# Will this change to a Trainium2 kernel pass its check?

The kernel runs 3 model parts in a row (pythia1b, helium, granmoe) on the 8 cores of one Trainium2 chip. It is written with Tile and Bass and kept as a source tree under src/, which a build step joins into one file. The check builds it, runs it in the instruction-level simulator with the race detector on, and compares the outputs with a reference. The source before the change passes.

## The change

~~~diff
--- a/src/common/exchange.py
+++ b/src/common/exchange.py
@@ -53,9 +53,9 @@
     return Mark(k.ports[name].arrived, k.ports[name].total, None)
 def sent(k, name):
     return Mark(k.ports[name].sent, k.ports[name].own, None)
-def signal(k, name, *after):
+def signal(k, name, buffers, *after):
     port = _open(k, name, after)
-    inst = k.pool.remote_sem_update_broadcast(port.arrived, port.sent)
+    inst = k.pool.remote_sem_update_broadcast(port.arrived, port.sent, release=[k.a[buffer] for buffer in buffers.split()])
     port.total = inst.ins.remote_sem_inc()
 def scatter(k, name, send, recv, *after):
     _send(k, name, recv, send, after, rearrange="R p S t -> S p R t")
--- a/src/granmoe/body.py
+++ b/src/granmoe/body.py
@@ -7,7 +7,7 @@
 from src.helium import finish as h_finish
 def decode(k):
     k.act.preload_act_table_set("natural_log_exp_and_others")
-    lane_1 = h_body.down_lane(k, 1, ("dve", "act", "act", "act", "dve", "act", "dve", "act"))
+    lane_1 = h_body.down_lane(k, 1, ("act",))
     lane_0 = h_finish.fold_on_dve(k, 0)
     squared = project.inputs(k, 6)
     take(lane_1, 2)
--- a/src/granmoe/prepare.py
+++ b/src/granmoe/prepare.py
@@ -46,6 +46,7 @@
         k.hold(on, *k.stream.marks("v_stage"))
         by_lane = k.a["v_past"][:, lane].rearrange("p (b e) -> p b e", b=SEQS)
         k.values_made += (k.done(engine, copy(by_lane[:, seqs], source[:, lane, seqs])),)
+        yield
 def _turned(k, w, outs):
     by_cos, by_sin = (k.a["f_tmp"][:, n, :].rearrange("p (d h e) -> p d h e", d=TILES, h=2) for n in range(2))
     k.hold(k.dve, k.now("dve"))
@@ -72,8 +73,8 @@
     k.hold(k.dve, k.loaded["g_wv"])
     yield from _gained(k, k.a["g_wv"], (k.a["f_v"], k.a["f_v"]))
 def cross_output(k):
-    k.hold(k.dve, k.loaded["g_wo"])
     for q in range(4):
         here, there = slice(32 * q, 32 * q + 32), slice(32 * (q ^ 2), 32 * (q ^ 2) + 32)
         k.output_crossed = k.done("dve", k.dve.tensor_copy(k.a["g_wo"][here, 1, :], k.a["g_wo"][there, 0, :]))
+        yield
 
--- a/src/granmoe/project.py
+++ b/src/granmoe/project.py
@@ -9,9 +9,10 @@
     k.pool.memset(k.a["g_x"], 0.0)
     k.cleared = k.settle("pool", k.pool.memset(k.a["g_mix"], 0.0))
 def keep_residual(k):
+    k.hold(k.pool, arrival(k, "y"))
     for j in range(2):
-        k.hold(k.pool, arrival(k, f"y{j}"))
-        k.kept[j] = k.done("pool", k.pool.tensor_copy(k.a["y_last"][:, j], k.a[f"recv_y{j}"][:, 0:4, HALF - SEQS :]))
+        last = k.a["recv_y"][:, 0:4, (j + 1) * HALF - SEQS : (j + 1) * HALF]
+        k.kept = k.done("pool", k.pool.tensor_copy(k.a["y_last"][:, j], last))
 def inputs(k, bank):
     k.bank(bank)
     out = k.a.f32(bank, P, TILES * SEQS)
--- a/src/helium/body.py
+++ b/src/helium/body.py
@@ -1,5 +1,7 @@
 from src.common import exchange
 from src.common.exchange import arrival, sent
+from src.common.kit import take
+from src.granmoe import prepare
 from src.helium import down, gate_up, norm
 from src.helium.config import HID_TILES
 ROOT_BANK = 1
@@ -12,11 +14,13 @@
         if f == 1:
             norm.root(k, ROOT_BANK)
             k.act.preload_act_table_set("silu_and_others")
-            exchange.signal(k, "read", k.root_summed)
+            exchange.signal(k, "read", "recv_x", k.root_summed)
+    crossed = prepare.cross_output(k)
     for f in range(HID_TILES):
         filled = gate_up.product(k, f, 1)
         gate_up.scale(k, f, filled)
         gate_up.join(k, f)
+        take(crossed, f // 2 % 2)
     k.gate_up_done = k.now("pe")
 def decoded_parts(k):
     k.hold(k.act, sent(k, "part_a"))
--- a/src/helium/gate_up.py
+++ b/src/helium/gate_up.py
@@ -1,6 +1,7 @@
 from src.common.kit import ACT, ALU
 from src.common.shapes import HALF
 from src.helium.config import tile_rows
+from src.helium.norm import of_tile
 BANKS = (0, 2, 3, 4, 5, 6, 7)
 def _weights(k, name, i, lane, f):
     if name == "w_gate":
@@ -19,7 +20,7 @@
             w, loaded = _weights(k, ("w_gate", "h_up")[which], i, lane, f)
             k.hold(k.pe, loaded)
             first, last = lane == i == 0, lane == 1 and i == 7
-            inst = k.pe.matmul(out, w, k.a[f"recv_y{lane}"][:, i, :], start=first and which == 0, stop=last, skip_group_check=True)
+            inst = k.pe.matmul(out, w, of_tile(k, i, lane), start=first and which == 0, stop=last, skip_group_check=True)
     return k.done("pe", inst)
 def scale(k, f, filled):
     rows = tile_rows(f)
--- a/src/helium/norm.py
+++ b/src/helium/norm.py
@@ -5,21 +5,25 @@
 from src.common.shapes import CORES, HALF, P
 from src.helium.config import WIDTH
 from src.pythia1b.plan import GAIN_H
-def scale_input(k, lane):
-    k.hold(k.dve, k.squared[lane], k.kept[lane])
+def squares(k, n):
+    k.hold(k.act, arrival(k, "y"))
+    half = k.a["recv_y"][:, 4 * n : 4 * n + 4].rearrange("p i f -> p (i f)")
+    k.squared = k.done("act", k.act.activation(k.a[f"h_sq{n}"].rearrange("p r t -> p (r t)"), half, ACT.Square))
+def scale_input(k):
+    k.hold(k.dve, k.squared, k.kept)
     for i in range(CORES):
-        y, gain = k.a[f"recv_y{lane}"][:, i, :], k.a["gains"][:, GAIN_H + 2 * i + lane : GAIN_H + 2 * i + lane + 1]
-        k.scaled[lane] = k.done("dve", k.dve.tensor_scalar(y, y, gain, None, ALU.mult))
-def squares(k, lane):
-    k.hold(k.act, arrival(k, f"y{lane}"))
-    k.squared[lane] = k.done("act", k.act.activation(k.a[f"h_sq{lane}"], k.a[f"recv_y{lane}"], ACT.Square))
+        for j in range(2):
+            gain = k.a["gains"][:, GAIN_H + 2 * i + j : GAIN_H + 2 * i + j + 1]
+            k.scaled = k.done("dve", k.dve.tensor_scalar(of_tile(k, i, j), of_tile(k, i, j), gain, None, ALU.mult))
+def of_tile(k, i, lane):
+    return k.a["recv_y"][:, i, lane * HALF : (lane + 1) * HALF]
 def add_squares(k):
-    lane_0, lane_1 = k.a["h_sq0"], k.a["h_sq1"]
-    exact = lane_1.rearrange("p r t -> p (r t)").bitcast(F32).rearrange("p (r t) -> p r t", r=4)
-    k.hold(k.dve, *k.squared)
-    k.settle("dve", k.dve.tensor_tensor(lane_0, lane_0, lane_1, ALU.add))
-    k.settle("dve", k.dve.tensor_tensor(exact, lane_0[:, 0:4], lane_0[:, 4:8], ALU.add))
-    k.square_sums = k.done("dve", k.dve.tensor_tensor(lane_0[:, 0:2], exact[:, 0:2], exact[:, 2:4], ALU.add))
+    half_0, half_1 = k.a["h_sq0"], k.a["h_sq1"]
+    exact = half_1.rearrange("p r t -> p (r t)").bitcast(F32).rearrange("p (r t) -> p r t", r=4)
+    k.hold(k.dve, k.squared)
+    k.settle("dve", k.dve.tensor_tensor(half_0, half_0, half_1, ALU.add))
+    k.settle("dve", k.dve.tensor_tensor(exact, half_0[:, 0:4], half_0[:, 4:8], ALU.add))
+    k.square_sums = k.done("dve", k.dve.tensor_tensor(half_0[:, 0:2], exact[:, 0:2], exact[:, 2:4], ALU.add))
 def root(k, bank):
     k.bank(bank)
     k.hold(k.pe, k.square_sums)
--- a/src/pythia1b/finish.py
+++ b/src/pythia1b/finish.py
@@ -17,16 +17,12 @@
                     out = k.a[to][there, :, at + P * m : at + P * m + QUAD]
                     k.residual_turned = k.done("dve", k.dve.transpose(out, rows[:, m]))
         yield
-def _add(k, half, lane, parts):
-    bias, x = k.a["bias"][:, B_OUT + lane : B_OUT + lane + 1], k.a[f"x_{half}"][:, lane, :]
+def fold(k, half):
+    k.hold(k.dve, arrival(k, f"part_{half}"))
+    take(sum_parts(k, k.a["recv_p"]))
     k.hold(k.dve, k.residual_turned, k.now("dve"))
-    return k.done("dve", k.dve.scalar_tensor_tensor(k.a[f"own_{half}"][:, lane, :], x, bias, parts, ALU.add, ALU.add))
-def fold_b(k, lane):
-    k.hold(k.dve, arrival(k, f"part_b{lane}"))
-    take(sum_parts(k, k.a[f"recv_p{lane}"]))
-    return _add(k, "b", lane, k.a["fold_tmp"][:, 0, :HALF])
-def fold_a(k):
-    k.hold(k.dve, arrival(k, "part_a"))
-    take(sum_parts(k, k.a["recv_pa"]))
-    return [_add(k, "a", j, k.a["fold_tmp"][:, 0, j * HALF : (j + 1) * HALF]) for j in range(2)][-1]
+    for j in range(2):
+        bias, x, parts = k.a["bias"][:, B_OUT + j : B_OUT + j + 1], k.a[f"x_{half}"][:, j, :], k.a["fold_tmp"][:, 0, j * HALF : (j + 1) * HALF]
+        own = k.dve.scalar_tensor_tensor(k.a[f"own_{half}"][:, j, :], x, bias, parts, ALU.add, ALU.add)
+    return k.done("dve", own)
 
--- a/src/pythia1b/plan.py
+++ b/src/pythia1b/plan.py
@@ -26,11 +26,8 @@
     ("x_b", "act", 16896, (P, 2, HALF), BF16, "down_b", "up"),
     ("x_a", "act", 17664, (P, 2, HALF), BF16, "down_b", "decode"),
     ("send_p", "act", 21504, (P, TILES, HALF), BF16, "down_b", "gate_up"),
-    ("recv_p0", "act", 27648, (P, 8, HALF), BF16, "front", "down_a"),
-    ("recv_p1", "act", 30720, (P, 8, HALF), BF16, "front", "down_a"),
-    ("recv_pa", "act", 27648, (P, 8, 2 * HALF), BF16, "gate_up", "decode"),
-    ("recv_y0", "act", 6144, (P, 8, HALF), BF16, "down_b", "gate_up"),
-    ("recv_y1", "act", 9216, (P, 8, HALF), BF16, "down_b", "gate_up"),
+    ("recv_p", "act", 27648, (P, 8, 2 * HALF), BF16, "front", "decode"),
+    ("recv_y", "act", 6144, (P, 8, 2 * HALF), BF16, "down_b", "gate_up"),
     ("own_b", "const", 4096, (P, 2, HALF), BF16, "down_b", "decode"),
     ("own_a", "const", 4864, (P, 2, HALF), BF16, "hdown", "decode"),
     ("fold_tmp", "act", 12288, (P, 2, 2 * HALF), F32, "down_b", "decode"),
--- a/src/pythia1b/second.py
+++ b/src/pythia1b/second.py
@@ -1,5 +1,5 @@
 from src.common import exchange
-from src.common.exchange import arrival, both_lanes, lane_of, row_transfer, sent
+from src.common.exchange import arrival, both_lanes, row_transfer, sent
 from src.common.fold import to_rows
 from src.common.kit import take
 from src.common.shapes import HALF
@@ -17,18 +17,14 @@
     take(prepare.fold_weights(k))
     k.weights_folded = k.now("dve")
 def down(k, half, tiles):
+    if half == "a":
+        k.hold(k.act, sent(k, "part_b"))
     for n, d in enumerate(tiles):
-        if not half:
-            k.hold(k.act, sent(k, f"part_b{d % 2}"))
-        mlp.down_tiles(k, [d], half, slice(0, HALF), 4 + n % 4, k.a["send_p"][:, d : d + 1, :])
+        mlp.down_tiles(k, [d], "ab".index(half), slice(0, HALF), 4 + n % 4, k.a["send_p"][:, d : d + 1, :])
         yield
     k.parts_kept, k.down_done = k.now("act"), k.now("pe")
-def down_half_b(k):
-    for lane in range(2):
-        take(down(k, 1, range(lane, 16, 2)))
-        exchange.scatter(k, f"part_b{lane}", lane_of(k.a["send_p"], lane), k.a[f"recv_p{lane}"], k.parts_kept)
-def send_half_a(k):
-    exchange.scatter(k, "part_a", both_lanes(k.a["send_p"]), k.a["recv_pa"], k.parts_kept, arrival(k, "y1"))
+def send_parts(k, half, *after):
+    exchange.scatter(k, f"part_{half}", both_lanes(k.a["send_p"]), k.a["recv_p"], k.parts_kept, *after)
 def turn_keys(k):
     transposed = [prepare.transpose_keys(k, group, bank) for group, bank in enumerate(KEY_BANKS)]
     k.hold(k.dve, k.weights_folded)
@@ -36,10 +32,9 @@
     for group, bank in enumerate(KEY_BANKS):
         prepare.keep_keys(k, group, bank, transposed[group], ("dve", "act")[group % 2])
     k.keys_made = (k.now("dve"), k.now("act"))
-def gather_half_b(k, lane):
-    folded = finish.fold_b(k, lane)
-    exchange.gather(k, f"y{lane}", k.a["own_b"][:, lane, :], k.a[f"recv_y{lane}"], folded, arrival(k, f"part_b{lane}"), k.keys_read)
-    return folded
+def gather_half_b(k):
+    k.folded_b = finish.fold(k, "b")
+    exchange.gather(k, "y", k.a["own_b"].rearrange("p j t -> p (j t)"), k.a["recv_y"], k.folded_b, arrival(k, "part_b"), k.keys_read)
 def turn_rows(k, half, *ready):
     halves = [(slice(96 * n, 96 * n + 96), k.a["piece"][:, n, :]) for n in range(2)]
     return to_rows(k, k.a[f"own_{half}"], halves, ROWS_BANK, ("act", "act"), *ready)
--- a/src/schedule.py
+++ b/src/schedule.py
@@ -41,23 +41,21 @@
         exchange.all_sent(k)
     store.decoded(k)
 def finish_first(k, section):
-    section.finish("recv_y0", k.scaled[0])
+    section.finish("recv_y", k.scaled)
     section.finish_loads("w_gate")
-    finish_banks(k, section, 0)
-    section.finish("recv_y1", k.scaled[1])
-    finish_banks(k, section, *range(1, 8))
+    finish_banks(k, section, *range(8))
     section.finish("h_sq0", k.square_sums)
     section.finish_loads("h_up_lo h_up_hi h_down v_stage g_wo")
     section.finish("x w_v w_q w_k h_a h_m w_up", k.up_done)
     section.finish("w_o w_down hid_a hid_b mix_t", k.down_done)
     section.finish("send_p", k.parts_kept)
-    section.finish("recv_p0 recv_p1 fold_tmp own_b", k.folded_b)
+    section.finish("recv_p fold_tmp own_b", k.folded_b)
     section.finish("x_own x_a x_b", k.residual_turned)
     section.finish("piece rows_b", k.pieces_b[-1])
     section.finish("k_past", k.keys_read)
     section.finish("keys_t", k.keys_repeated)
     section.finish("f_q f_k f_v", k.weights_folded)
-    section.finish("y_last", k.kept[1])
+    section.finish("y_last", k.kept)
     section.finish("g_x g_mix", k.cleared)
     section.finish("rows_2", k.small["biases"].now())
     section.finish_others(k.up_done)
@@ -65,7 +63,8 @@
     section.finish("h_hid h_root h_tmp0 h_tmp1", k.joined[-1])
     section.finish("h_down recv_x", k.now("pe"))
     finish_banks(k, section, 2, 3, 4, 0)
-    section.finish("w_gate h_up_lo h_up_hi recv_y0 recv_y1", k.gate_up_done)
+    section.finish("w_gate h_up_lo h_up_hi recv_y", k.gate_up_done)
+    section.finish("g_wo", k.output_crossed)
     section.finish("h_sq0", k.root_summed)
     section.finish("send_x", k.shared)
     section.finish("send_h", k.now("dve"), k.now("act"))
@@ -83,7 +82,6 @@
         store.rows_landed(k, section, rows)
     out(k)
 def layer_one(k):
-    k.squared, k.kept, k.scaled = ([None] * 2 for _ in range(3))
     for sp_half, act_half in zip(load.prompt(k, 0), load.prompt(k, 1)):
         k.stream.load(k.sp, *sp_half)
         k.stream.load(k.act, *act_half)
@@ -93,46 +91,50 @@
     vectors.load_own(k)
     k.stream.feed(g_load.projections(k) + g_load.keys(k))
     prompt.projections(k, prompt.front(k))
-    k.stream.feed(h_load.gate(k) + h_load.up_low(k), k.k_filled)
+    k.stream.feed(h_load.gate(k), k.k_filled)
     prompt.attention_and_up(k)
     k.hold(k.pool, k.softmax_done)
     project.clear(k)
     second.up_first_half(k, range(2))
     second.prepare_on_dve(k)
-    second.down_half_b(k)
+    take(second.down(k, "b", range(16)))
+    second.send_parts(k, "b")
     second.turn_keys(k)
     second.up_first_half(k, range(2, 8))
-    k.folded_b = [second.gather_half_b(k, lane) for lane in range(2)][-1]
-    k.stream.feed(h_load.up_high(k) + h_load.down(k) + g_load.output(k), k.up_done, arrival(k, "y1"), sent(k, "y1"))
+    second.gather_half_b(k)
+    k.stream.feed(h_load.up_low(k), arrival(k, "y"), sent(k, "y"))
+    k.stream.feed(h_load.up_high(k) + h_load.down(k) + g_load.output(k), k.up_done)
     prepare.repeat_keys(k)
     project.keep_residual(k)
-    half_a = second.down(k, 0, range(16))
-    take(half_a, 8)
+    half_a = second.down(k, "a", range(16))
+    for n in range(2):
+        take(half_a, 2)
+        h_norm.squares(k, n)
+    take(half_a, 2)
     k.pieces_b = second.turn_rows(k, "b", k.folded_b)
-    second.send_rows(k, "b", *k.pieces_b, arrival(k, "y1"))
+    second.send_rows(k, "b", *k.pieces_b, arrival(k, "y"))
     prepare.load_library(k)
-    for lane in range(2):
-        take(half_a, 2)
-        h_norm.squares(k, lane)
     take(half_a)
-    second.send_half_a(k)
+    second.send_parts(k, "a", arrival(k, "y"))
     k.stream.feed(g_load.values(k), k.down_done)
-    h_norm.scale_input(k, 0)
-    h_norm.scale_input(k, 1)
+    h_norm.scale_input(k)
     h_norm.add_squares(k)
 def layer_two(k):
     h_body.gate_and_up(k)
-    exchange.signal(k, "gated", k.gate_up_done)
+    exchange.signal(k, "gated", "recv_h0 recv_h1 rows_h0 rows_h1", k.gate_up_done)
     prepare.clear_parts(k)
     h_body.decoded_parts(k)
     exchange.gather(k, "x", k.a["send_x"], k.a["recv_x"], k.shared, arrival(k, "read"))
 def end_of_layer_two(k):
-    prepare.sort_values(k)
-    folded_a = finish.fold_a(k)
-    take(h_body.down_lane(k, 0, ("act",)))
+    lane_0, sorted_values = h_body.down_lane(k, 0, ("act",)), prepare.sort_values(k)
+    take(sorted_values, 3)
+    folded_a = finish.fold(k, "a")
+    for _ in range(2):
+        take(lane_0, 2)
+        take(sorted_values, 1)
+    take(lane_0)
     h_body.send_lane(k, 0)
     second.rows_a(k, folded_a)
-    prepare.cross_output(k)
 def layer_three(k):
     g_body.decode(k)
     exchange.to_root(k, [g_finish.parts(k)])
~~~

## Review

The change merges recv_y0 and recv_y1 into recv_y, the recv_p tiles into recv_p, and alters several orders. Which waits, ports and semaphores does src/common/exchange.py set for scatter, gather and signal?

~~~text
$ cat -n src/common/exchange.py | sed -n '1,80p'
1	from typing import NamedTuple
2	from concourse.libnrt import PhysicalAddress
3	from concourse.replica_groups import get_dma_mask_from_physical, logical_to_physical_core_id
4	from src.common.order import Mark
5	from src.common.shapes import CORES, OWN
6	NODE_CORES, ALL_ENGINES = 128, 16
7	class Port:
8	    def __init__(self, k, name):
9	        self.arrived, self.sent = (k.tc.alloc_semaphore(f"{kind}_{name}") for kind in ("arrived", "sent"))
10	        self.total, self.own = 0, k.pool.remote_dma_broadcast_local_sem_inc
11	def _open(k, name, after):
12	    port = k.ports[name] = Port(k, name)
13	    k.hold(k.pool, *after)
14	    return port
15	def _send(k, name, out, in_, after, **pattern):
16	    port = _open(k, name, after)
17	    inst = k.pool.remote_dma_broadcast_einops(out, in_, port.arrived, port.sent, **pattern)
18	    port.total = inst.ins.remote_sem_inc()
19	class Job(NamedTuple):
20	    name: str
21	    transfers: list
22	    after: tuple
23	    from_root: bool = True
24	def to_root(k, jobs):
25	    ports = [Port(k, job.name) for job in jobs]
26	    for port, job in zip(ports, jobs):
27	        senders = range(0 if job.from_root else 1, CORES)
28	        port.total, port.own = sum(_engines(r) for r in senders) * len(job.transfers), ALL_ENGINES * len(job.transfers)
29	        k.ports[job.name] = port
30	    for arm in k.pool.switch_core_id(n=NODE_CORES):
31	        rank = arm.logical % CORES
32	        root = PhysicalAddress.from_phys(logical_to_physical_core_id(arm.logical - rank))
33	        mask = get_dma_mask_from_physical(arm.pa.phys, root.phys)
34	        assert mask.bit_count() == _engines(rank)
35	        for port, job in zip(ports, jobs):
36	            for mark in job.after:
37	                k.pool.wait_ge(mark.sem, mark.value)
38	            sent = 0
39	            if rank or job.from_root:
40	                for to, source in job.transfers:
41	                    k.pool.remote_dma(to(rank), source, port.arrived, port.sent, root.pnc, root.rid, mask)
42	                    sent += _engines(rank)
43	            if rank:
44	                k.pool.sem_inc(port.arrived, port.total)
45	            if sent < port.own:
46	                k.pool.sem_inc(port.sent, port.own - sent)
47	def all_sent(k):
48	    for name in k.ports:
49	        k.hold(k.pool, sent(k, name))
50	def _engines(rank):
51	    return ALL_ENGINES if rank < CORES // 2 else 8
52	def arrival(k, name):
53	    return Mark(k.ports[name].arrived, k.ports[name].total, None)
54	def sent(k, name):
55	    return Mark(k.ports[name].sent, k.ports[name].own, None)
56	def signal(k, name, *after):
57	    port = _open(k, name, after)
58	    inst = k.pool.remote_sem_update_broadcast(port.arrived, port.sent)
59	    port.total = inst.ins.remote_sem_inc()
60	def scatter(k, name, send, recv, *after):
61	    _send(k, name, recv, send, after, rearrange="R p S t -> S p R t")
62	def lane_of(ap, lane):
63	    return ap.rearrange("p (i j) t -> p j i t", j=2)[:, lane]
64	def both_lanes(ap):
65	    return ap.rearrange("p (i j) t -> p i (j t)", j=2)
66	def gather(k, name, mine, every, *after):
67	    _send(k, name, every, mine, after, repeat="R p f -> S p R f")
68	def row_transfer(piece, rows):
69	    return lambda rank: rows[:, rank * OWN : (rank + 1) * OWN], piece
~~~

Each exchange opens its own pair of semaphores, and the waits given to signal, scatter, gather and to_root sit on the pool engine ahead of the send or update; all_sent waits there for the sent semaphores and sends nothing. What order of steps do the layer functions in the second half of src/schedule.py give, before the change?

~~~text
$ cat -n src/schedule.py | sed -n '81,160p'
81	def stored(k, rows, out):
82	    with k.open(rows) as section:
83	        store.rows_landed(k, section, rows)
84	    out(k)
85	def layer_one(k):
86	    k.squared, k.kept, k.scaled = ([None] * 2 for _ in range(3))
87	    for sp_half, act_half in zip(load.prompt(k, 0), load.prompt(k, 1)):
88	        k.stream.load(k.sp, *sp_half)
89	        k.stream.load(k.act, *act_half)
90	    vectors.load_gains(k)
91	    vectors.load_small(k)
92	    k.stream.feed(load.projections(k) + load.up(k) + load.out(k))
93	    vectors.load_own(k)
94	    k.stream.feed(g_load.projections(k) + g_load.keys(k))
95	    prompt.projections(k, prompt.front(k))
96	    k.stream.feed(h_load.gate(k) + h_load.up_low(k), k.k_filled)
97	    prompt.attention_and_up(k)
98	    k.hold(k.pool, k.softmax_done)
99	    project.clear(k)
100	    second.up_first_half(k, range(2))
101	    second.prepare_on_dve(k)
102	    second.down_half_b(k)
103	    second.turn_keys(k)
104	    second.up_first_half(k, range(2, 8))
105	    k.folded_b = [second.gather_half_b(k, lane) for lane in range(2)][-1]
106	    k.stream.feed(h_load.up_high(k) + h_load.down(k) + g_load.output(k), k.up_done, arrival(k, "y1"), sent(k, "y1"))
107	    prepare.repeat_keys(k)
108	    project.keep_residual(k)
109	    half_a = second.down(k, 0, range(16))
110	    take(half_a, 8)
111	    k.pieces_b = second.turn_rows(k, "b", k.folded_b)
112	    second.send_rows(k, "b", *k.pieces_b, arrival(k, "y1"))
113	    prepare.load_library(k)
114	    for lane in range(2):
115	        take(half_a, 2)
116	        h_norm.squares(k, lane)
117	    take(half_a)
118	    second.send_half_a(k)
119	    k.stream.feed(g_load.values(k), k.down_done)
120	    h_norm.scale_input(k, 0)
121	    h_norm.scale_input(k, 1)
122	    h_norm.add_squares(k)
123	def layer_two(k):
124	    h_body.gate_and_up(k)
125	    exchange.signal(k, "gated", k.gate_up_done)
126	    prepare.clear_parts(k)
127	    h_body.decoded_parts(k)
128	    exchange.gather(k, "x", k.a["send_x"], k.a["recv_x"], k.shared, arrival(k, "read"))
129	def end_of_layer_two(k):
130	    prepare.sort_values(k)
131	    folded_a = finish.fold_a(k)
132	    take(h_body.down_lane(k, 0, ("act",)))
133	    h_body.send_lane(k, 0)
134	    second.rows_a(k, folded_a)
135	    prepare.cross_output(k)
136	def layer_three(k):
137	    g_body.decode(k)
138	    exchange.to_root(k, [g_finish.parts(k)])
139	    g_body.rows(k)
140	    exchange.to_root(k, [from_first_columns(k, f"rows_h{n}", k.pieces_h[n]) for n in range(2)])
141	def from_first_columns(k, rows, *ready):
142	    return exchange.Job(rows, [row_transfer(k.a[rows][:, :OWN], k.a[rows])], ready, from_root=False)
~~~

The port semaphores are allocated per name. Which byte ranges and phase lifetimes does src/pythia1b/plan.py give to the tiles near recv_p and recv_y?

~~~text
$ cat -n src/pythia1b/plan.py | sed -n '1,80p'
1	from src.common.arena import BF16, F32
2	from src.common.shapes import HALF, OWN, P, T, TILES
3	BUFFERS = [
4	    ("x", "w1", 0, (P, 3, 2048), BF16, "front", "front"),
5	    ("w_v", "w1", 12288, (P, 2, 2048), BF16, "front", "qk"),
6	    ("w_q", "w1", 20480, (P, 2, 2048), BF16, "front", "qk"),
7	    ("w_k", "w1", 28672, (P, 2, 2048), BF16, "front", "qk"),
8	    ("h_a", "w1", 36864, (P, TILES, T), BF16, "front", "qk"),
9	    ("h_m", "w1", 49280, (P, TILES, T), BF16, "front", "up"),
10	    ("w_up", "w2", 0, (P, 2, 8192), BF16, "front", "up"),
11	    ("w_o", "w3", 0, (P, 2, 2048), BF16, "front", "down_a"),
12	    ("w_down", "w3", 8192, (P, 8, 2048), BF16, "front", "down_a"),
13	    ("hid_b", "act", 0, (P, 8, HALF), BF16, "attend", "down_b"),
14	    ("hid_a", "act", 3072, (P, 8, HALF), BF16, "down_b", "down_a"),
15	    ("q_t", "act", 6144, (P, 2, T), BF16, "qk", "attend"),
16	    ("k_t", "act", 7680, (P, 2, T), BF16, "qk", "attend"),
17	    ("trig_raw", "act", 9216, (32, 2, T // 32, 32), BF16, "front", "qk"),
18	    ("junk", "act", 12288, (P, 2048), BF16, "front", "front"),
19	    ("v_r", "act", 13824, (P, 3, OWN), BF16, "qk", "attend"),
20	    ("probs", "act", 11520, (P, 3, T), BF16, "attend", "attend"),
21	    ("probs_t", "act", 9216, (P, 3, T), BF16, "attend", "attend"),
22	    ("mix_t", "act", 15360, (P, 2, T), BF16, "attend", "down_a"),
23	    ("rope_tab", "act", 16896, (64, 2, T), BF16, "front", "attend"),
24	    ("rope_tmp", "act", 18432, (64, 2, T), F32, "attend", "attend"),
25	    ("x_own", "act", 66176, (P, 3, OWN), BF16, "front", "down_b"),
26	    ("x_b", "act", 16896, (P, 2, HALF), BF16, "down_b", "up"),
27	    ("x_a", "act", 17664, (P, 2, HALF), BF16, "down_b", "decode"),
28	    ("send_p", "act", 21504, (P, TILES, HALF), BF16, "down_b", "gate_up"),
29	    ("recv_p0", "act", 27648, (P, 8, HALF), BF16, "front", "down_a"),
30	    ("recv_p1", "act", 30720, (P, 8, HALF), BF16, "front", "down_a"),
31	    ("recv_pa", "act", 27648, (P, 8, 2 * HALF), BF16, "gate_up", "decode"),
32	    ("recv_y0", "act", 6144, (P, 8, HALF), BF16, "down_b", "gate_up"),
33	    ("recv_y1", "act", 9216, (P, 8, HALF), BF16, "down_b", "gate_up"),
34	    ("own_b", "const", 4096, (P, 2, HALF), BF16, "down_b", "decode"),
35	    ("own_a", "const", 4864, (P, 2, HALF), BF16, "hdown", "decode"),
36	    ("fold_tmp", "act", 12288, (P, 2, 2 * HALF), F32, "down_b", "decode"),
37	    ("piece", "act", 67712, (96, 2, OWN), BF16, "down_a", "decode"),
38	    ("rows_b", "act", 36864, (96, 2, 2048), BF16, "down_a", "gate_up"),
39	    ("rows_a", "w3", 0, (96, 2, 2048), BF16, "gate_up", "final"),
40	    ("gains", "const", 0, (P, 88), F32, "front", "final"),
41	    ("rows_8", "const", 4096, (9, 1024), BF16, "front", "front"),
42	    ("rows_1", "const", 352, (4, P), BF16, "front", "front"),
43	    ("rows_2", "act", 68736, (15, OWN), BF16, "front", "decode"),
44	    ("bias", "const", 928, (P, 20), F32, "front", "final"),
45	    ("stats", "const", 1024, (P, 3, 24), F32, "front", "front"),
46	    ("moments", "const", 1312, (P, 3, 2), F32, "front", "front"),
47	    ("norm_scale", "const", 1344, (P, 3), F32, "front", "front"),
48	    ("act_sums", "const", 1376, (P, 4), F32, "front", "front"),
49	    ("row_max", "const", 1408, (P, 3, 2), F32, "front", "down_a"),
50	    ("row_sum", "const", 1440, (P, 3, 2), F32, "front", "down_a"),
51	]
52	GAIN_A, BIAS_A, GAIN_M, BIAS_M, GAIN_H, GAIN_G = 0, 16, 32, 48, 64, 80
53	B_Q, B_K, B_V, B_O, B_DOWN, B_UP, B_OUT = 0, 2, 4, 6, 8, 10, 18
~~~

The listing holds the old tiles; the diff puts recv_p at act bytes 27648 upward, and recv_y at 6144, each spanning both old lane tiles. Which files does src/ hold?

~~~text
$ wc -l src/*
    1 src/NAME
  206 src/build.py
   64 src/common/arena.py
   26 src/common/consts.py
   69 src/common/exchange.py
   34 src/common/fold.py
   39 src/common/kit.py
   19 src/common/norms.py
   80 src/common/order.py
   11 src/common/shapes.py
   20 src/common/store.py
   21 src/common/stream.py
   80 src/common/vectors.py
    9 src/common/warm.py
   79 src/granmoe/attend.py
   33 src/granmoe/body.py
   14 src/granmoe/config.py
   26 src/granmoe/finish.py
   21 src/granmoe/load.py
   37 src/granmoe/plan.py
   78 src/granmoe/prepare.py
   58 src/granmoe/project.py
   36 src/helium/body.py
    5 src/helium/config.py
   42 src/helium/down.py
   18 src/helium/finish.py
   35 src/helium/gate_up.py
   17 src/helium/load.py
   32 src/helium/norm.py
   24 src/helium/plan.py
   23 src/main.py
   50 src/pythia1b/attend.py
    8 src/pythia1b/config.py
   31 src/pythia1b/finish.py
   20 src/pythia1b/load.py
   57 src/pythia1b/mlp.py
   29 src/pythia1b/norm.py
   53 src/pythia1b/plan.py
   45 src/pythia1b/project.py
   66 src/pythia1b/prompt.py
    9 src/pythia1b/rope.py
   52 src/pythia1b/second.py
   33 src/pythia1b/spread.py
  142 src/schedule.py
 1852 total
~~~

The two scatters of half b become one, and so do its two gathers. What do the steps of src/pythia1b/second.py hold before the change?

~~~text
$ cat -n src/pythia1b/second.py | sed -n '1,52p'
1	from src.common import exchange
2	from src.common.exchange import arrival, both_lanes, lane_of, row_transfer, sent
3	from src.common.fold import to_rows
4	from src.common.kit import take
5	from src.common.shapes import HALF
6	from src.granmoe import prepare
7	from src.pythia1b import finish, mlp
8	ROWS_BANK = 1
9	UP_BANKS = (6, 7, 5, 1, 6, 7, 0, 2)
10	KEY_BANKS = (0, 2, 3, 4)
11	def up_first_half(k, tiles):
12	    for f in tiles:
13	        mlp.gelu(k, f, 0, UP_BANKS[f], mlp.up(k, f, 0, UP_BANKS[f]))
14	    k.up_done = k.now("pe")
15	def prepare_on_dve(k):
16	    take(finish.turn_residual(k))
17	    take(prepare.fold_weights(k))
18	    k.weights_folded = k.now("dve")
19	def down(k, half, tiles):
20	    for n, d in enumerate(tiles):
21	        if not half:
22	            k.hold(k.act, sent(k, f"part_b{d % 2}"))
23	        mlp.down_tiles(k, [d], half, slice(0, HALF), 4 + n % 4, k.a["send_p"][:, d : d + 1, :])
24	        yield
25	    k.parts_kept, k.down_done = k.now("act"), k.now("pe")
26	def down_half_b(k):
27	    for lane in range(2):
28	        take(down(k, 1, range(lane, 16, 2)))
29	        exchange.scatter(k, f"part_b{lane}", lane_of(k.a["send_p"], lane), k.a[f"recv_p{lane}"], k.parts_kept)
30	def send_half_a(k):
31	    exchange.scatter(k, "part_a", both_lanes(k.a["send_p"]), k.a["recv_pa"], k.parts_kept, arrival(k, "y1"))
32	def turn_keys(k):
33	    transposed = [prepare.transpose_keys(k, group, bank) for group, bank in enumerate(KEY_BANKS)]
34	    k.hold(k.dve, k.weights_folded)
35	    k.hold(k.act, k.weights_folded)
36	    for group, bank in enumerate(KEY_BANKS):
37	        prepare.keep_keys(k, group, bank, transposed[group], ("dve", "act")[group % 2])
38	    k.keys_made = (k.now("dve"), k.now("act"))
39	def gather_half_b(k, lane):
40	    folded = finish.fold_b(k, lane)
41	    exchange.gather(k, f"y{lane}", k.a["own_b"][:, lane, :], k.a[f"recv_y{lane}"], folded, arrival(k, f"part_b{lane}"), k.keys_read)
42	    return folded
43	def turn_rows(k, half, *ready):
44	    halves = [(slice(96 * n, 96 * n + 96), k.a["piece"][:, n, :]) for n in range(2)]
45	    return to_rows(k, k.a[f"own_{half}"], halves, ROWS_BANK, ("act", "act"), *ready)
46	def rows_a(k, folded):
47	    k.hold(k.act, sent(k, "rows_b"))
48	    k.pieces_a = turn_rows(k, "a", folded)
49	    send_rows(k, "a", *k.pieces_a, arrival(k, "part_a"))
50	def send_rows(k, half, *after):
51	    halves = [row_transfer(k.a["piece"][:, n, :], k.a[f"rows_{half}"][:, n]) for n in range(2)]
52	    exchange.to_root(k, [exchange.Job(f"rows_{half}", halves, after)])
~~~

The count f // 2 % 2 in take(crossed, f // 2 % 2) is 1 for f of 2, 3, 6, 7 and so on, while cross_output has four quarters and now yields after each. What is HID_TILES in src/, and which lines involve g_wo and output_crossed?

~~~text
$ grep -rnE 'HID_TILES|output_crossed|g_wo|recv_h|tile_rows|values_made|warm_wide|LANES|HIDDEN' src
src/schedule.py:50:    section.finish_loads("h_up_lo h_up_hi h_down v_stage g_wo")
src/common/warm.py:6:def warm_wide(k, count, bank, moving):
src/pythia1b/config.py:5:HIDDEN = 1024
src/pythia1b/config.py:6:HID_TILES = 8
src/pythia1b/config.py:8:LANES = 8
src/pythia1b/spread.py:3:from src.pythia1b.config import LANES
src/pythia1b/spread.py:13:    x = k.a["x"][:, n, :].rearrange("p (i q j) -> p i j q", i=2, j=LANES)
src/pythia1b/spread.py:15:        last = k.pe.transpose(out[:, d % 2, n * P : (n + 1) * P], x[:, d // LANES, d % LANES, :], k.a["ident"])
src/pythia1b/mlp.py:3:from src.pythia1b.config import HID_TILES, LANES
src/pythia1b/mlp.py:5:HIDDEN_OF = ("hid_a", "hid_b")
src/pythia1b/mlp.py:10:    cols = by_tile(k.a["w_up"], LANES)[:, d, :].rearrange("p (q g) -> p g q", g=HID_TILES)[:, f, :]
src/pythia1b/mlp.py:31:    hid = k.a[HIDDEN_OF[half]][:, f, :]
src/pythia1b/mlp.py:38:    for f in range(HID_TILES):
src/pythia1b/mlp.py:39:        parts.append((f"w_down{f // 2}", k.hid_ready[half, f], k.a["w_down"][:, f, :], k.a[HIDDEN_OF[half]][:, f, tokens]))
src/pythia1b/project.py:3:from src.pythia1b.config import LANES, ROWS
src/pythia1b/project.py:7:    w = by_tile(k.a["w_v"], LANES)
src/pythia1b/project.py:18:    w = by_tile(k.a[name], LANES)
src/pythia1b/load.py:2:from src.pythia1b.config import LANES
src/pythia1b/load.py:11:            loads.append((f"{name}{half}", k.a[name][:, half, :], rows_by_block(k.ins["pythia1b_" + name], 2, LANES)[:, half, :]))
src/pythia1b/load.py:14:    w = rows_by_block(k.ins["pythia1b_w_up"], 2, LANES)
src/granmoe/body.py:4:from src.common.warm import warm_wide
src/granmoe/body.py:33:    warm_wide(k, 5, 4, k.a["g_wo"][:, 0, :512])
src/granmoe/config.py:4:LANES = 4
src/granmoe/plan.py:3:from src.granmoe.config import COLUMNS, HEAD, LANES, NEW, PADDED, PAIRS, ROWS, SEQS, TILES
src/granmoe/plan.py:6:    ("k_past", "act", 36864, (ROWS, SEQS, LANES * HEAD), BF16, "front", "up"),
src/granmoe/plan.py:7:    ("v_stage", "w3", 8192, (ROWS, SEQS, LANES * HEAD), BF16, "gate_up", "decode"),
src/granmoe/plan.py:8:    ("v_past", "w3", 20480, (ROWS, LANES, SEQS * HEAD), BF16, "hdown", "decode"),
src/granmoe/plan.py:13:    ("g_wo", "w2", 28672, (P, 2, 1024), BF16, "down_a", "final"),
src/granmoe/plan.py:31:    ("g_diff", "w1", SMALL + 1856, (P, LANES, 48), F32, "hdown", "decode"),
src/granmoe/plan.py:32:    ("g_p", "w1", SMALL + 2624, (P, LANES, 48), BF16, "hdown", "decode"),
src/granmoe/prepare.py:5:from src.granmoe.config import COLUMNS, HEAD, LANES, NEW, PAST, ROWS, SEQS, TILES
src/granmoe/prepare.py:18:    out = k.a.bf16(bank, P, GROUP, LANES, ROWS)
src/granmoe/prepare.py:20:        for lane in range(LANES):
src/granmoe/prepare.py:42:    source, k.values_made = k.a["v_stage"].rearrange("p b (l e) -> p l b e", l=LANES), ()
src/granmoe/prepare.py:48:        k.values_made += (k.done(engine, copy(by_lane[:, seqs], source[:, lane, seqs])),)
src/granmoe/prepare.py:75:    k.hold(k.dve, k.loaded["g_wo"])
src/granmoe/prepare.py:78:        k.output_crossed = k.done("dve", k.dve.tensor_copy(k.a["g_wo"][here, 1, :], k.a["g_wo"][there, 0, :]))
src/granmoe/attend.py:4:from src.granmoe.config import LANES, NEW, PADDED, PAIRS, ROWS, SCORE_SCALE, SEQS
src/granmoe/attend.py:6:    return ROWS if lane < LANES - 1 else NEW + 1
src/granmoe/attend.py:10:    out = k.a.f32(bank, P, LANES, 48)
(87 lines in all)
~~~

The size of the loop over f decides how many quarters are crossed. What constants does src/helium/config.py give?

~~~text
$ cat -n src/helium/config.py | sed -n '1,5p'
1	HIDDEN = 880
2	HID_TILES = 7
3	WIDTH = 2048
4	def tile_rows(f):
5	    return min(128, HIDDEN - 128 * f)
~~~

src/helium/config.py sets HID_TILES to 7, so the takes occur at f of 2, 3 and 6: three steps for four quarters, and q of 3 is left out. Where does src/helium/plan.py place h_down?

~~~text
$ cat -n src/helium/plan.py | sed -n '1,24p'
1	from src.common.arena import BF16, F32
2	from src.common.shapes import HALF, P, TILES
3	from src.helium.config import HIDDEN
4	BUFFERS = [
5	    ("w_gate", "w1", 0, (P, 8, 2 * HIDDEN), BF16, "attend", "gate_up"),
6	    ("h_up_lo", "w1", 28160, (P, 6, 2 * HIDDEN), BF16, "attend", "gate_up"),
7	    ("h_up_hi", "w1", 49280, (P, 2, 2 * HIDDEN), BF16, "down_a", "gate_up"),
8	    ("h_down", "w2", 0, (P, 7, 2048), BF16, "down_a", "hdown"),
9	    ("h_sq0", "act", 18432, (P, 8, HALF), BF16, "down_a", "gate_up"),
10	    ("h_sq1", "act", 45056, (P, 8, HALF), BF16, "down_a", "gate_up"),
11	    ("h_hid", "act", 0, (P, 7, HALF), BF16, "gate_up", "hdown"),
12	    ("h_root", "act", 69248, (P, HALF), F32, "gate_up", "gate_up"),
13	    ("h_tmp0", "act", 33792, (P, 2, HALF), F32, "gate_up", "gate_up"),
14	    ("h_tmp1", "act", 35328, (P, 2, HALF), F32, "gate_up", "gate_up"),
15	    ("send_h", "act", 21504, (P, TILES, HALF), BF16, "hdown", "decode"),
16	    ("send_x", "const", 5632, (P, 192), BF16, "hdown", "decode"),
17	    ("recv_h0", "act", 6144, (P, 8, HALF), BF16, "hdown", "decode"),
18	    ("recv_h1", "act", 9216, (P, 8, HALF), BF16, "hdown", "decode"),
19	    ("recv_x", "act", 18432, (P, 8, 192), BF16, "hdown", "decode"),
20	    ("y_last", "const", 6016, (P, 2, 4, 24), BF16, "down_a", "decode"),
21	    ("own_h", "act", 15360, (P, 2, HALF), BF16, "decode", "decode"),
22	    ("rows_h0", "w1", 0, (96, 2048), BF16, "hdown", "final"),
23	    ("rows_h1", "w1", 4096, (96, 2048), BF16, "hdown", "final"),
24	]
~~~

The crossed rows of g_wo are read in layer three. What does src/granmoe/attend.py read of g_wo?

~~~text
$ cat -n src/granmoe/attend.py | sed -n '35,79p'
35	        k.bank(bank)
36	    k.hold(k.pe, powers)
37	    p, total, new = k.a["g_p"], k.a.f32(banks[0], P, 48), k.a.f32(banks[1], P, 48)
38	    for lane in range(LANES):
39	        rows = rows_of(lane)
40	        last = k.pe.matmul(total, k.a["ones"][:rows, :], p[:rows, lane, :], start=lane == 0, stop=lane == LANES - 1)
41	    summed = k.done("pe", last)
42	    weighed = k.done("pe", k.pe.matmul(new, k.a["pick_new"], p[: NEW + 1, LANES - 1, :], start=True, stop=True))
43	    tmp = k.a["g_tmp"]
44	    k.hold(k.dve, summed)
45	    k.settle("dve", k.dve.reciprocal(tmp[:, 0, :], total))
46	    k.dve.tensor_tensor(tmp[:, 0, :], tmp[:, 0, :], k.a["parity"].rearrange("p r a g -> p (r a g)"), ALU.mult)
47	    k.hold(k.dve, weighed)
48	    v = k.a["g_v"].unsqueeze(2).broadcast_to([P, SEQS, 2])
49	    both = k.dve.tensor_tensor(tmp[:, 1, :].rearrange("p (t g) -> p t g", g=2), new.rearrange("p (t g) -> p t g", g=2), v, ALU.mult)
50	    ready = k.done("dve", both)
51	    for bank in banks:
52	        k.release(bank, ready)
53	def mix(k, bank):
54	    k.bank(bank)
55	    k.hold(k.pe, *k.values_made)
56	    out, p = k.a.f32(bank, P, 48), k.a["g_p"]
57	    for pair in range(PAIRS):
58	        for lane in range(LANES):
59	            v, weights = k.a["v_past"][:, lane, P * pair : P * (pair + 1)], p[:ROWS, lane, 4 * pair : 4 * pair + 4]
60	            last = k.pe.matmul(out[:, 4 * pair : 4 * pair + 4], v, weights, start=lane == 0, stop=lane == LANES - 1)
61	    tmp = k.a["g_tmp"]
62	    k.hold(k.dve, k.done("pe", last), k.now("dve"))
63	    added = k.settle("dve", k.dve.tensor_tensor(tmp[:, 2, :], tmp[:, 1, :], out, ALU.add))
64	    k.release(bank, added)
65	    mixed = k.a["g_mix"][:, :PAIRS].rearrange("p r a g -> p (r a g)")
66	    return k.done("dve", k.dve.tensor_tensor(mixed, tmp[:, 2, :], tmp[:, 0, :], ALU.mult))
67	def output(k, bank, mixed):
68	    k.bank(bank)
69	    k.hold(k.pe, mixed)
70	    out = k.a.f32(bank, P, 256)
71	    for i in range(4):
72	        for g in range(2):
73	            weights = k.a["g_mix"][:, :, :, g].rearrange("p r a -> p (r a)")
74	            rows, w = out[PADDED * i : PADDED * (i + 1), :], k.a["g_wo"][:, g, 256 * i : 256 * i + 256]
75	            last = k.pe.matmul(rows, weights, w, start=g == 0, stop=g == 1)
76	    k.hold(k.act, k.done("pe", last))
77	    kept = k.done("act", k.act.copy(k.a["recv_z"][:, 0, :], out))
78	    k.release(bank, kept)
79	    return kept
~~~

Which part of g_wo does the load in src/granmoe/load.py write itself?

~~~text
$ cat -n src/granmoe/load.py | sed -n '1,21p'
1	from src.common.shapes import P
2	from src.granmoe.config import LANES, SEQS
3	PIECES = 8
4	def _past(k, name):
5	    return k.ins["granmoe_" + name][:, 0].rearrange("b (p l) e -> p b (l e)", l=LANES)
6	def keys(k):
7	    return [("k_past", k.a["k_past"], _past(k, "k_past"))]
8	def values(k):
9	    source, loads = _past(k, "v_past"), []
10	    for n in range(PIECES):
11	        seqs = slice(n * SEQS // PIECES, (n + 1) * SEQS // PIECES)
12	        loads.append((f"v_stage{n}", k.a["v_stage"][:, seqs], source[:, seqs]))
13	    return loads
14	def projections(k):
15	    loads = []
16	    for name, to in (("w_q", "g_wq"), ("w_k", "g_wk"), ("w_v", "g_wv")):
17	        src = k.ins["granmoe_" + name].rearrange("(i p j) c -> p i (j c)", p=P, j=2)
18	        loads.append((to, k.a[to].rearrange("p (i j) c -> p i (j c)", j=2), src))
19	    return loads
20	def output(k):
21	    return [("g_wo", k.a["g_wo"][:, 0, :], k.ins["granmoe_w_o"][:, :])]
~~~

The earlier listing was cut at 40 of 87 lines and did not show all uses. Where in src/granmoe and src/schedule.py does g_wo, output_crossed or cross_output appear, so that a fourth step could be found?

~~~text
$ grep -rnE 'g_wo|output_crossed|cross_output' src
src/schedule.py:50:    section.finish_loads("h_up_lo h_up_hi h_down v_stage g_wo")
src/schedule.py:135:    prepare.cross_output(k)
src/granmoe/body.py:33:    warm_wide(k, 5, 4, k.a["g_wo"][:, 0, :512])
src/granmoe/plan.py:13:    ("g_wo", "w2", 28672, (P, 2, 1024), BF16, "down_a", "final"),
src/granmoe/prepare.py:74:def cross_output(k):
src/granmoe/prepare.py:75:    k.hold(k.dve, k.loaded["g_wo"])
src/granmoe/prepare.py:78:        k.output_crossed = k.done("dve", k.dve.tensor_copy(k.a["g_wo"][here, 1, :], k.a["g_wo"][there, 0, :]))
src/granmoe/attend.py:74:            rows, w = out[PADDED * i : PADDED * (i + 1), :], k.a["g_wo"][:, g, 256 * i : 256 * i + 256]
src/granmoe/load.py:21:    return [("g_wo", k.a["g_wo"][:, 0, :], k.ins["granmoe_w_o"][:, :])]
~~~

output in src/granmoe/load.py writes slot 0 of g_wo, and the mentions of g_wo and cross_output show no other writer of slot 1, so rows 96 to 127 stay as w_up left them. How does the simulator judge such a read: which lines in lib/ name a read of memory whose last writer was a different tensor, or of an unwritten part of a tensor?

~~~text
$ grep -rnE 'check_uninitialized|[Uu]ninitialized.{0,30}(read|SBUF|memory)|reads? (of )?(unwritten|uninit)|(another|different|other) tensor'"'"'s|nothing wrote|no writer' lib/concourse
(library or docs, not printed)
~~~

The stub bass_interp_rust.pyi, near line 462, shows that the check is on by default and raises for unwritten bytes or another tensor's. The stream waits and the race record of the release tiles are left open.

## Verdict

1. cross_output now yields after each of four quarters and is advanced in gate_and_up by take(crossed, f // 2 % 2). HID_TILES is 7 (src/helium/config.py line 2), so f of 2, 3 and 6 take one step each and the others none. Quarters 0, 1 and 2 run; quarter 3 does not. Before, cross_output ran all four in one call at schedule.py line 135, which is removed.
2. The load (src/granmoe/load.py line 21) writes g_wo[:, 0, :]. The grep over src/ shows prepare.py line 78 as the one writer of slot 1. Rows 96 to 127 of slot 1 therefore stay unwritten in g_wo.
3. g_wo starts at 28672 of w2; slot 1 is 30720 to 32768, inside w_up (0 to 32768). h_down ends at 7 * 2048 * 2 = 28672. The bytes are still those of w_up.
4. attend.output (line 74) reads g_wo[:, g, ...] for g of 0 and 1 on all partitions. The simulator's check raises on another tensor's bytes by default.
5. Closed: part_a waits for arrival y, which each core sends after its fold of recv_p; send_p is rewritten after sent(part_b); recv_y and recv_p keep the union of the old byte ranges.
6. Open: the waits of the h_up_hi, h_down and g_wo loads, which follow up_low, and the release lists in the race detector were not followed to the end. They weigh less.

Forecast: bad read.

## The check

~~~text
tile_stack_pythia1b_helium_granmoe.py: 42 modules, 1690 lines
E   concourse.bass_interp.WorkerFailure: Worker process crashed during simulation: 1 (exit code 1), 2 (exit code 1), 3 (exit code 1), 4 (exit code 1), 5 (exit code 1), 6 (exit code 1), 7 (exit code 1), 8 (exit code 1)
E   Worker 1 raised RuntimeError: Attempt to read data for sbuf tensor timed_kernel/g_wo_1506 (id: 71) accessed memory that's potentially conflicting with
E     - timed_kernel/w_up_167 (debug: Some(OpDebugInfo(OpDebugInfoData { op_name: None, tensorizer_id: None, filename: Some("tile_stack_pythia1b_helium_granmoe.py"), lineno: Some(43), bass_funcname: Some("common_arena__Arena.whole"), kernel_name: Some("test_tile_stack_pythia1b_helium_granmoe:timed_kernel"), 
E    [len(self.mem_ids) = 105]
E   caused by RuntimeError: in instruction I-4569: OpDebugInfo(OpDebugInfoData { op_name: None, tensorizer_id: None, filename: Some("tile_stack_pythia1b_helium_granmoe.py"), lineno: Some(608), bass_funcname: Some("granmoe_attend__output"), kernel_name: Some("test_tile_stack_pythia1b_helium_granmoe:timed_kernel"), 
E   (The other workers' errors are in this exception's `raised`, and on stderr.)
1 failed
~~~

## Finding the cause

The check stopped on a read of g_wo in granmoe attend output that conflicts with w_up, as forecast. Do four steps of cross_output, at f of 1, 2, 5 and 6, let the kernel pass?

The message names g_wo, read in attend.output (src/granmoe/attend.py lines 74 and 75), and w_up as the tensor that last wrote bytes of it. The changed cross_output yields after each of its four quarters, and gate_and_up advances it by take(crossed, f // 2 % 2). With HID_TILES of 7 the counts for f of 0 to 6 are 0, 0, 1, 1, 0, 0, 1, a sum of 3. Quarter 3, which fills rows 96 to 127 of slot 1 from rows 32 to 63 of slot 0, is never issued, because the generator is not advanced after the loop. The load writes slot 0 alone, so those rows still hold w_up. The count (f + 1) // 2 % 2 gives 0, 1, 1, 0, 0, 1, 1, a sum of 4.

~~~diff
--- a/src/helium/body.py
+++ b/src/helium/body.py
@@ -20,7 +20,7 @@
         filled = gate_up.product(k, f, 1)
         gate_up.scale(k, f, filled)
         gate_up.join(k, f)
-        take(crossed, f // 2 % 2)
+        take(crossed, (f + 1) // 2 % 2)
     k.gate_up_done = k.now("pe")
 def decoded_parts(k):
     k.hold(k.act, sent(k, "part_a"))
~~~

The read of g_wo should find all four quarters of slot 1 written, and the kernel likely passes. The copies stay spread over the second pass of gate_and_up on DVE. The open points, the release lists and the load order, could likely show only if another error hid behind this one.

~~~text
tile_stack_pythia1b_helium_granmoe.py: 42 modules, 1690 lines
Relative error of output 0 in the simulator: 4.123e-03
Relative error of output 1 in the simulator: 4.884e-03
Relative error of output 2 in the simulator: 4.925e-03
1 passed
~~~

## Why

The change makes cross_output in src/granmoe/prepare.py yield after each of its four quarter copies, and gate_and_up in src/helium/body.py advances it by take(crossed, f // 2 % 2). With HID_TILES of 7 those counts sum to 3, so the last copy, into rows 96 to 127 of slot 1 of g_wo, was not issued. The load fills slot 0 alone, and the check stopped in granmoe attend output at a read of g_wo conflicting with w_up. Replacing only the count by (f + 1) // 2 % 2, which sums to 4, made the kernel pass.

In these versions slot 1 of g_wo was complete for attend.output where all four copies were issued, in one call or spread over the loop, and incomplete where three were.

Read before the verdict: src/common/exchange.py:1-80, src/schedule.py:81-160, src/pythia1b/plan.py:1-80, src/pythia1b/second.py:1-52, src/helium/config.py:1-5, src/helium/plan.py:1-24, src/granmoe/attend.py:35-79, src/granmoe/load.py:1-21.
